# Will this change to a Trainium2 kernel pass its check?

The kernel runs 3 model parts in a row (falcon3, mt5d, qwen306) on the 8 cores of one Trainium2 chip. It is written with Tile and Bass and kept as a source tree under src/, which a build step joins into one file. The check builds it, runs it in the instruction-level simulator with the race detector on, and compares the outputs with a reference. The source before the change passes.

## The change

~~~diff
--- a/src/mt5d/memory.py
+++ b/src/mt5d/memory.py
@@ -20,8 +20,7 @@
         for j in range(6):
             mm = k.pe.matmul(b[:, 160 * m:160 * m + 160], p.wck[:, j, 128 * m:128 * m + 128], p.memT[:, j, :],
                              start=m == 0 and j == 0, stop=j == 5, skip_group_check=True)
-    p.keys_done = k.P.up(mm)
-    k.V.wait(p.keys_done)
+    k.V.wait(k.P.up(mm))
     k.V.up(k.dve.tensor_copy(p.ck[:], b[:, 0:480].rearrange("p (m n) -> p m n", m=3)))
     for t, n, dst, bank in ((0, 128, p.cv, 7), (1, 32, p.cv2, 5)):
         b = k.bank[bank]
--- a/src/schedule.py
+++ b/src/schedule.py
@@ -102,9 +102,7 @@
     down.send(k, 1)
     memory.tail(k)
     with Section(k):
-        q_load.keys(k, 0, 8)
-        q_load.front(k)
-        q_load.values(k, 0, 1)
+        q_load.keys(k, 0, 4)
         cross.first(k)
     with Section(k):
         cross.second(k)
@@ -115,7 +113,11 @@
     k.x.gather(p.h_all[:], p.hn[:].rearrange("p i n -> p (i n)"), "R p f -> S p R f")
     with Section(k):
         tables(k, GELU)
+        q_load.keys(k, 4, 8)
+        q_load.front(k)
+        q_load.values(k, 0, 1)
         reduce.add_up(k, 1, 4, k.A)
+        k.turner.run(k, 7, (5, 6, 7))
     with Section(k):
         k.w.hold_for(p.h_all)
         q_load.values(k, 1, 5)
@@ -129,7 +131,7 @@
         k.pool.memset(p.sum2[:], 0.0)
         p.zeroed = k.G.up(k.pool.memset(p.qpad[:], 0.0))
         warm(k, 5, 2)
-        k.turner.run(k, 16, (0, 1, 2, 3, 7))
+        k.turner.run(k, 9, (0, 1, 2, 3, 7))
         reduce.rows(k, (4, 6))
         k.section.uses("G", p.qpad, p.qrow, p.sum2)
     reduce.send(k)
~~~

## Review

The diff removes the attribute keys_done from memory.py and moves q_load and turner calls in schedule.py. Who else reads keys_done in src, and where are q_load, turner and their callers defined?

~~~text
$ grep -rnE 'keys_done|q_load|turner|class Section|def hold_for' src
src/schedule.py:9:from src.qwen306 import attention as q_attention, cache, config as q_config, ffn as q_ffn, load as q_load, plan as q_plan, qkv as q_qkv
src/schedule.py:105:        q_load.keys(k, 0, 8)
src/schedule.py:106:        q_load.front(k)
src/schedule.py:107:        q_load.values(k, 0, 1)
src/schedule.py:121:        q_load.values(k, 1, 5)
src/schedule.py:132:        k.turner.run(k, 16, (0, 1, 2, 3, 7))
src/schedule.py:138:        q_load.values(k, 5, 8)
src/schedule.py:139:        q_load.rest(k)
src/schedule.py:180:    k.turner = cache.Turner(k)
src/common/lines.py:21:class Section:
src/common/stream.py:23:    def hold_for(self, *tensors):
src/mt5d/memory.py:23:    p.keys_done = k.P.up(mm)
src/mt5d/memory.py:24:    k.V.wait(p.keys_done)
~~~

The grep shows keys_done at memory.py lines 23 and 24 and nowhere else in src, the turner built as cache.Turner at schedule.py:180, and Section at common/lines.py:21. What stands around the moved calls in schedule.py, and which banks and tiles are used there?

~~~text
$ cat -n src/schedule.py | sed -n '78,150p'
78	        qkv.begin(k, reduce.add_up(k, 0, 4, k.V))
79	        qkv.mask(k)
80	        down.product(k, (13,))
81	        factor = p.norm.factors(k.bank[5], p.small[0:32, 15:16])
82	        down.product(k, (14, 15))
83	        k.section.uses("VA", p.small)
84	    with Section(k):
85	        qkv.keys_values(k, factor)
86	    qkv.send(k)
87	    with Section(k):
88	        qkv.query(k, "wq", 4, factor)
89	        memory.turn(k)
90	        warm(k, 1, 2)
91	        memory.project(k)
92	    memory.send(k)
93	    with Section(k):
94	        m_attention.first(k)
95	    with Section(k):
96	        m_attention.second(k)
97	        out.add_to_x(k, "wo", 7)
98	        p.norm.begin(p.x[:], "mt5d_g_c", p.x_in, p.h)
99	        warm(k, 2, 3)
100	        qkv.query(k, "wcq", 1, sums=0)
101	        k.G.wait(p.q_in)
102	    down.send(k, 1)
103	    memory.tail(k)
104	    with Section(k):
105	        q_load.keys(k, 0, 8)
106	        q_load.front(k)
107	        q_load.values(k, 0, 1)
108	        cross.first(k)
109	    with Section(k):
110	        cross.second(k)
111	        out.add_to_x(k, "wco", 1)
112	        p.norm.begin(p.x[:], "mt5d_g_m", p.x_in)
113	        p.norm.scaled(k.bank[2], p.hn[:], (3, 3))
114	        k.section.uses("V", p.hn)
115	    k.x.gather(p.h_all[:], p.hn[:].rearrange("p i n -> p (i n)"), "R p f -> S p R f")
116	    with Section(k):
117	        tables(k, GELU)
118	        reduce.add_up(k, 1, 4, k.A)
119	    with Section(k):
120	        k.w.hold_for(p.h_all)
121	        q_load.values(k, 1, 5)
122	        m_ffn.run(k)
123	    m_ffn.send(k)
124	def qwen306(k):
125	    p = k.q
126	    with Section(k):
127	        tables(k, LN_EXP)
128	        k.pool.memset(p.qrow[:], 0.0)
129	        k.pool.memset(p.sum2[:], 0.0)
130	        p.zeroed = k.G.up(k.pool.memset(p.qpad[:], 0.0))
131	        warm(k, 5, 2)
132	        k.turner.run(k, 16, (0, 1, 2, 3, 7))
133	        reduce.rows(k, (4, 6))
134	        k.section.uses("G", p.qpad, p.qrow, p.sum2)
135	    reduce.send(k)
136	    with Section(k):
137	        k.w.hold_sent(k.m.next)
138	        q_load.values(k, 5, 8)
139	        q_load.rest(k)
140	        q_qkv.take_x(k, 4)
141	        warm(k, 7, 4)
142	        q_qkv.turn(k, *q_qkv.project(k, 5))
143	        warm(k, 7, 5)
144	        full, s2 = q_attention.scores(k)
145	        done = q_attention.rows(k, full, s2)
146	        warm(k, 5, 7)
147	        q_attention.mixed(k, done)
148	        q_ffn.parts(k, p.wo, p.mix, 2, 2, p.part[0], p.mix_in, p.w_in["wo"])
149	    q_ffn.send(k, p.sum1, p.part[0])
150	    k.is_first = k.sp.partition_id() == 0
~~~

Those lines show that the section opened at 116 calls add_up at 118 and that the old turner.run at 132 takes 16 turns in one call. From schedule.py:180 the Turner is in qwen306/cache.py: what does each turn read, write and wait on, and does a second run continue correctly?

~~~text
$ cat -n src/qwen306/cache.py | sed -n '1,60p'
1	from src.common.arena import BF16
2	class Turner:
3	    def __init__(self, k):
4	        self.next = 0
5	    def run(self, k, count, banks):
6	        p, free = k.q, {}
7	        for i in range(count):
8	            b, bank = self.next, banks[i % len(banks)]
9	            self.next += 1
10	            ps = k.bank[bank].bitcast(BF16)
11	            k.P.wait(free.get(bank), p.w_in["k_rows"][b // 2])
12	            for t in range(4):
13	                full = k.pe.transpose(ps[:, 128 * t:128 * t + 128], p.k_rows[:, b, t, :], k.c.ident[:])
14	            line, copy = (k.A, k.act.copy) if b % 5 in (1, 3) else (k.V, k.dve.tensor_copy)
15	            line.wait(k.P.up(full))
16	            free[bank] = line.up(copy(p.kT[:, b, :], ps[:, 0:512]))
17	        k.section.uses("P", p.k_rows, k.c.ident)
18	        k.section.uses("VA", p.kT, *(k.bank[i] for i in banks))
19	        return list(free.values())
~~~

The turner question stands open beside this one. From schedule.py:105 to 107 the moved calls are q_load.keys, front and values in qwen306/load.py: which tiles and queues do they issue on, and what do they wait for?

~~~text
$ cat -n src/qwen306/load.py | sed -n '1,60p'
1	def paired(k, name, source):
2	    dst = getattr(k.q, name)
3	    src = k.ins["qwen306_" + source].rearrange("(c p m) n -> p c (m n)", p=128, m=2)
4	    k.q.w_in[name] = [k.w.load(dst, dst[:].rearrange("p (c m) n -> p c (m n)", m=2), src)]
5	def plain(k, name, source):
6	    dst = getattr(k.q, name)
7	    k.q.w_in[name] = [k.w.load(dst, dst[:], k.ins["qwen306_" + source].rearrange("(k p) n -> p k n", p=128))]
8	def past(k, name, source, lo, hi):
9	    dst = getattr(k.q, name)
10	    src = k.ins[source].rearrange("b o (p t) d -> p (b o) (t d)", p=128)
11	    for h in range(lo, hi):
12	        mark = k.w.load(dst, dst[:, 2 * h:2 * h + 2].rearrange("p b t d -> p b (t d)"), src[:, 2 * h:2 * h + 2, :])
13	        k.q.w_in.setdefault(name, []).append(mark)
14	def keys(k, lo, hi):
15	    past(k, "k_rows", "qwen306_k_past", lo, hi)
16	def front(k):
17	    for n in ("wq", "wk", "wv"):
18	        paired(k, n, "w_" + n[1:])
19	def values(k, lo, hi):
20	    past(k, "v_past", "qwen306_v_past", lo, hi)
21	def rest(k):
22	    plain(k, "wo", "w_o")
23	    paired(k, "gate", "w_gate")
24	    paired(k, "up", "w_up")
25	    plain(k, "down", "w_down")
~~~

cache.py:6-18 shows that a run starts with free empty, so line 11 makes no wait on a bank at its first turn, and that ACT and DVE write p.kT; load.py:12 loads k_rows and v_past through k.w, and lines 4 and 7 load the weights. Open hazards: kT over a live tile; banks 5, 6, 7 overwritten unread; DVE or ACT order; the load order. From Section at common/lines.py:21, what waits does a Section put in, and when does uses give memory back?

~~~text
$ cat -n src/common/lines.py | sed -n '1,75p'
1	class Counter:
2	    def __init__(self, k, name):
3	        self.sem, self.n, self.base = k.tc.alloc_semaphore(name), 0, 0
4	        k.counters.append(self)
5	    def up(self, ins, by=1):
6	        ins.then_inc(self.sem, by)
7	        self.n += by
8	        return self, self.n
9	class Line(Counter):
10	    def __init__(self, k, eng, name):
11	        super().__init__(k, name)
12	        self.eng, self.seen, self.name = eng, {}, name
13	    def wait(self, *marks):
14	        for m in marks:
15	            if m is None:
16	                continue
17	            who, n = m
18	            if n > who.base and n > self.seen.get(who, 0):
19	                self.eng.wait_ge(who.sem, n - who.base)
20	                self.seen[who] = n
21	class Section:
22	    def __init__(self, k):
23	        self.k, self.done, self.rest = k, {}, {}
24	    def __enter__(self):
25	        for c in self.k.counters:
26	            c.base = c.n
27	        self.body = self.k.tc.tile_critical(done=self.done)
28	        self.body.__enter__()
29	        self.k.section = self
30	        return self
31	    def finish(self, mark, *tensors):
32	        who, n = mark
33	        self.done.setdefault((who.sem, n - who.base), []).extend(t[:] for t in tensors)
34	    def uses(self, engines, *tensors):
35	        for t in tensors:
36	            self.rest.setdefault(id(t), (t, set()))[1].update(engines)
37	    def __exit__(self, *exc):
38	        if exc[0] is None:
39	            for c in self.k.counters:
40	                if c.n > c.base:
41	                    self.finish((c, c.n))
42	            for t, engines in self.rest.values():
43	                lines = [getattr(self.k, e) for e in engines]
44	                lines = [c for c in lines if c.n > c.base]
45	                assert lines, f"no engine of {engines} has a mark here: {t.name}"
46	                for c in lines:
47	                    self.finish((c, c.n), t)
48	        self.k.section = None
49	        return self.body.__exit__(*exc)
~~~

The same hazards stand open. From cache.py:10-18 and load.py:9 the tiles are kT, k_rows and v_past: where are they placed in SBUF, by offset or by pool, and which other lines use them, h_all and hn?

~~~text
$ grep -rnE 'kT\b|k_rows|v_past|h_all|\bhn\b|memT|\bck\b|sum2' src
src/schedule.py:113:        p.norm.scaled(k.bank[2], p.hn[:], (3, 3))
src/schedule.py:114:        k.section.uses("V", p.hn)
src/schedule.py:115:    k.x.gather(p.h_all[:], p.hn[:].rearrange("p i n -> p (i n)"), "R p f -> S p R f")
src/schedule.py:120:        k.w.hold_for(p.h_all)
src/schedule.py:129:        k.pool.memset(p.sum2[:], 0.0)
src/schedule.py:134:        k.section.uses("G", p.qpad, p.qrow, p.sum2)
src/schedule.py:167:    k.x.to_first(p.sum2[:], lambda r: p.sum2[:, r, :], p.part[1][:])
src/schedule.py:169:        y2 = q_ffn.total(k, p.sum2, 3, p.y2T)
src/schedule.py:181:    into = (*f.mix_all, *f.x1_all, f.ssq_all, f.x1_own, *f.part_in, m.k_all, *m.v_all, m.ck_all, m.cv_all, m.h_all, m.part_in, m.next_in, q.sum1, q.sum2)
src/qwen306/plan.py:7:        self.v_past = B.take("q_v_past", [128, 16, 4, 128], BF16, (F_FFN2 + 1, Q_ATT))
src/qwen306/plan.py:8:        self.k_rows = B.take("q_k_rows", [128, 16, 4, 128], BF16, (F_FFN2 + 1, Q_QKV))
src/qwen306/plan.py:9:        self.kT = a.region("C", 16).take("q_kT", [128, 16, 512], BF16, (M_SELF, Q_ATT))
src/qwen306/plan.py:14:        self.sum2 = a.region("B0", 29.5).take("q_sum2", [128, 8, 128], BF16, (M_CO, Q_OUT))
src/qwen306/attention.py:12:            mm = k.pe.matmul(b[32 * j:32 * j + 32, :], p.qpad[:, 4 * j + i, :], p.kT[:, 4 * j + i, :], start=i == 0, stop=i == 3)
src/qwen306/attention.py:16:    k.section.uses("P", p.qrow, p.k, p.qpad, p.kT)
src/qwen306/attention.py:45:        k.P.wait(p.w_in["v_past"][i // 2])
src/qwen306/attention.py:47:            mm = k.pe.matmul(o[:, 2 * i:2 * i + 2], p.v_past[:, i, t, :], p.pT[:, t, 2 * i:2 * i + 2], start=False, stop=t == 3, skip_group_check=True)
src/qwen306/attention.py:50:    k.section.uses("P", p.p, p.pT, p.v, p.v_past, p.mix, c.ident)
src/qwen306/cache.py:11:            k.P.wait(free.get(bank), p.w_in["k_rows"][b // 2])
src/qwen306/cache.py:13:                full = k.pe.transpose(ps[:, 128 * t:128 * t + 128], p.k_rows[:, b, t, :], k.c.ident[:])
src/qwen306/cache.py:16:            free[bank] = line.up(copy(p.kT[:, b, :], ps[:, 0:512]))
src/qwen306/cache.py:17:        k.section.uses("P", p.k_rows, k.c.ident)
src/qwen306/cache.py:18:        k.section.uses("VA", p.kT, *(k.bank[i] for i in banks))
src/qwen306/load.py:15:    past(k, "k_rows", "qwen306_k_past", lo, hi)
src/qwen306/load.py:20:    past(k, "v_past", "qwen306_v_past", lo, hi)
src/common/shards.py:17:        "qwen306_k_past": (None, ALL, None, None), "qwen306_v_past": (None, ALL, None, None),
src/mt5d/plan.py:8:        self.memT = D.take("m_memT", [128, 6, 160], BF16, (F_FFN, M_QKV))
src/mt5d/plan.py:12:        self.ck = X.take("m_ck", [128, 3, 160], BF16, (M_QKV, M_SELF))
src/mt5d/plan.py:29:        self.h_all = B.take("m_h_all", [128, 8, 144], BF16, (M_CO, M_FFN))
src/mt5d/plan.py:52:        self.hn = E.take("m_hn", [128, 6, 24], BF16, (M_CO, M_FFN))
src/mt5d/memory.py:5:    p.memT_in = []
src/mt5d/memory.py:12:        p.memT_in.append(line.up(copy(p.memT[:, :, 128 * t:128 * t + n], b[:, 0:6 * n].rearrange("p (j n) -> p j n", j=6))))
src/mt5d/memory.py:13:    k.section.uses("P", p.mem, p.memT, c.ident)
src/mt5d/memory.py:17:    k.P.wait(*p.memT_in, *p.w_in["wck"], *p.w_in["wcv"])
src/mt5d/memory.py:21:            mm = k.pe.matmul(b[:, 160 * m:160 * m + 160], p.wck[:, j, 128 * m:128 * m + 128], p.memT[:, j, :],
src/mt5d/memory.py:25:    k.V.up(k.dve.tensor_copy(p.ck[:], b[:, 0:480].rearrange("p (m n) -> p m n", m=3)))
src/mt5d/memory.py:29:            mm = k.pe.matmul(b[0:n, 0:384], p.memT[:, j, 128 * t:128 * t + n], p.wcv[:, j, :], start=j == 0, stop=j == 5)
src/mt5d/memory.py:32:    k.section.uses("P", p.wck, p.wcv, p.memT)
src/mt5d/memory.py:33:    k.section.uses("VA", p.ck, p.cv, p.cv2, k.bank[5], k.bank[6], k.bank[7])
src/mt5d/memory.py:36:    k.x.gather(p.ck_all[:], p.ck[:].rearrange("p m n -> p (m n)"), "R p f -> S p R f")
(42 lines in all)
~~~

lines.py:18-19 skips a wait on a mark at or below the section's base, and 37-47 list a tensor given to uses at the last marks of the engines named there. kT lies in region C, and k_rows is taken through the handle B. The new GELU section both loads and turns k_rows, so cache.py:17 may release it at the P mark. From hold_for at common/stream.py:23, does k.w.load add the load's own mark for its destination?

~~~text
$ cat -n src/common/stream.py | sed -n '1,60p'
1	from src.common.lines import Counter
2	DEPTH = 6
3	class Stream:
4	    def __init__(self, k):
5	        self.k, self.line = k, k.S
6	        self.slots = [Counter(k, f"w{i}") for i in range(DEPTH)]
7	        self.depth, self.marks = 4, []
8	    def load(self, tensor, dst, src):
9	        slot = self.slots[len(self.marks) % DEPTH]
10	        self.line.wait((slot, slot.n))
11	        if len(self.marks) >= self.depth:
12	            self.line.wait(self.marks[-self.depth])
13	        mark = slot.up(self.line.eng.dma_start(out=dst, in_=src), 16)
14	        self.marks.append(mark)
15	        self.k.section.finish(mark, tensor)
16	        return mark
17	    def hold(self, *marks):
18	        self.line.wait(*marks)
19	    def hold_sent(self, tensor):
20	        sp = self.line.eng
21	        sp.clobber_nop([sp.lower_ap(tensor[:])])
22	        self.k.section.uses("P", tensor)
23	    def hold_for(self, *tensors):
24	        sp = self.line.eng
25	        sp.keepalive_nop([sp.lower_ap(t[:]) for t in tensors])
26	        self.k.section.uses("P", *tensors)
27	class Batch:
28	    def __init__(self, k, name, engine):
29	        self.k, self.count, self.tensors, self.engine = k, Counter(k, name), {}, engine
30	    def load(self, tensor, dst, src):
31	        self.count.up(self.engine.dma_start(out=dst, in_=src), 16)
32	        self.tensors[id(tensor)] = tensor
33	    def close(self):
34	        mark = (self.count, self.count.n)
35	        self.k.section.finish(mark, *self.tensors.values())
36	        return mark
~~~

Still open: banks 5 to 7, kT, and the release of k_rows. The stages M_SELF and M_CO and the handles B, D, E and X stand in the mt5d/plan.py lines of the last grep: which tiles are placed there, at which offsets and for how long, beside kT in region C and beside k_rows and v_past?

~~~text
$ cat -n src/mt5d/plan.py | sed -n '1,65p'
1	from src.common.arena import BF16, F32
2	from src.common.stages import F_DOWN2, F_FFN, F_FFN2, M_CO, M_CROSS, M_FFN, M_MID, M_OUT, M_QKV, M_SELF, Q_ATT, Q_QKV
3	class Plan:
4	    def __init__(self, a):
5	        self.w_in = {}
6	        D = a.region("D")
7	        self.mem = D.take("m_mem", [128, 2, 768], BF16, (F_FFN, M_QKV))
8	        self.memT = D.take("m_memT", [128, 6, 160], BF16, (F_FFN, M_QKV))
9	        self.wck = D.take("m_wck", [128, 6, 384], BF16, (F_FFN, M_QKV))
10	        self.wcv = D.take("m_wcv", [128, 6, 384], BF16, (F_FFN, M_QKV))
11	        X = a.region("X")
12	        self.ck = X.take("m_ck", [128, 3, 160], BF16, (M_QKV, M_SELF))
13	        self.cv = X.take("m_cv", [128, 384], BF16, (M_QKV, M_SELF))
14	        self.cv2 = X.take("m_cv2", [32, 384], BF16, (M_QKV, M_SELF))
15	        C = a.region("C")
16	        self.ck_all = C.take("m_ck_all", [128, 8, 480], BF16, (M_SELF, M_CROSS))
17	        self.cv_all = C.take("m_cv_all", [128, 8, 384], BF16, (M_SELF, M_CROSS))
18	        self.cv_tail = C.take("m_cv_tail", [128, 768], BF16, (M_SELF, M_CROSS))
19	        A = a.region("A")
20	        for n, last in (("wq", M_QKV), ("wk", M_QKV), ("wv", M_QKV), ("wo", M_MID), ("wcq", M_MID)):
21	            setattr(self, n, A.take("m_" + n, [128, 6, 768], BF16, (F_FFN, last)))
22	        B = a.region("B0")
23	        self.wco = B.take("m_wco", [128, 6, 768], BF16, (F_FFN2, M_CO))
24	        self.gate = B.take("m_gate", [128, 6, 256], BF16, (F_FFN2, M_FFN))
25	        self.up = B.take("m_up", [128, 6, 256], BF16, (F_FFN2, M_FFN))
26	        self.down = B.take("m_down", [128, 2, 768], BF16, (F_FFN2, M_FFN))
27	        self.k_all = B.take("m_k_all", [128, 8, 144], BF16, (M_QKV, M_SELF))
28	        self.v_all = [B.take(f"m_v_all{u}", [96, 768], BF16, (M_QKV, M_SELF)) for u in range(2)]
29	        self.h_all = B.take("m_h_all", [128, 8, 144], BF16, (M_CO, M_FFN))
30	        self.part_in = B.take("m_part_in", [128, 8, 144], BF16, (M_FFN, Q_ATT))
31	        self.next_in = B.take("m_next_in", [128, 8, 96], BF16, (M_FFN, Q_QKV))
32	        S = a.region("S", 4, 4)
33	        live = (F_DOWN2, Q_ATT)
34	        self.x = S.take("m_x", [128, 6, 32], F32, live)
35	        self.h = S.take("m_h", [128, 6, 32], BF16, live)
36	        self.hg = S.take("m_hg", [128, 6, 32], F32, live)
37	        self.sq = S.take("m_sq", [128, 6, 32], BF16, live)
38	        self.r = S.take("m_r", [128, 32], F32, live)
39	        self.q = S.take("m_q", [128, 6, 32], BF16, live)
40	        self.mix = S.take("m_mix", [128, 6, 32], BF16, live)
41	        self.mask = S.take("m_mask", [128, 192], BF16, live)
42	        self.small = S.take("m_small", [128, 16], F32, live)
43	        S = a.region("S", 13, 8)
44	        self.k = S.take("m_k", [128, 6, 24], BF16, (M_QKV, M_SELF))
45	        self.v = S.take("m_v", [32, 768], BF16, (M_QKV, M_SELF))
46	        self.p = [S.take(f"m_p{i}", [128, 192], BF16, (M_SELF, M_SELF)) for i in range(3)]
47	        self.pT = [S.take(f"m_pT{i}", [96, 2, 128], BF16, (M_SELF, M_SELF)) for i in range(3)]
48	        S = a.region("S", 13, 8)
49	        self.cp = [S.take(f"m_cp{i}", [128, 640], BF16, (M_CROSS, M_CROSS)) for i in range(3)]
50	        self.cpT = [S.take(f"m_cpT{i}", [128, 5, 128], BF16, (M_CROSS, M_CROSS)) for i in range(3)]
51	        E = a.region("E", 8, 8)
52	        self.hn = E.take("m_hn", [128, 6, 24], BF16, (M_CO, M_FFN))
53	        self.hid = E.take("m_hid", [128, 2, 192], BF16, (M_FFN, M_FFN))
54	        self.g = [E.take(f"m_g{i}", [128, 192], F32, (M_FFN, M_FFN)) for i in range(2)]
55	        self.part = E.take("m_part", [128, 8, 6, 24], BF16, (M_FFN, Q_ATT))
56	        self.next = E.take("m_next", [128, 6, 16], BF16, (M_FFN, Q_ATT))
57	        self.y1T = E.take("m_y1T", [128, 6, 24], BF16, (M_OUT, Q_ATT))
58	        self.y1r = E.take("m_y1r", [24, 768], BF16, (M_OUT, Q_ATT))
~~~

stream.py:13-15 adds each load's own slot mark for its tensor, so the done map holds the loads of k_rows too; mt5d/plan.py:15-18 takes 7680 BF16 elements per partition, 15360 bytes, which fits below kT if its 16 counts KB from the start of C, likely so. From the grep, kT is taken at qwen306/plan.py:9: which other tiles of that model lie in C or B0?

~~~text
$ cat -n src/qwen306/plan.py | sed -n '1,50p'
1	from src.common.arena import BF16, F32
2	from src.common.stages import F_FFN2, M_CO, M_SELF, Q_ATT, Q_FFN, Q_OUT, Q_QKV
3	class Plan:
4	    def __init__(self, a):
5	        self.w_in = {}
6	        B = a.region("B1")
7	        self.v_past = B.take("q_v_past", [128, 16, 4, 128], BF16, (F_FFN2 + 1, Q_ATT))
8	        self.k_rows = B.take("q_k_rows", [128, 16, 4, 128], BF16, (F_FFN2 + 1, Q_QKV))
9	        self.kT = a.region("C", 16).take("q_kT", [128, 16, 512], BF16, (M_SELF, Q_ATT))
10	        D = a.region("D")
11	        self.gate = D.take("q_gate", [128, 8, 384], BF16, (M_SELF, Q_FFN))
12	        self.up = D.take("q_up", [128, 8, 384], BF16, (M_SELF, Q_FFN))
13	        self.sum1 = a.region("X").take("q_sum1", [128, 8, 128], BF16, (M_CO, Q_OUT))
14	        self.sum2 = a.region("B0", 29.5).take("q_sum2", [128, 8, 128], BF16, (M_CO, Q_OUT))
15	        A = a.region("A")
16	        late = (M_SELF, Q_OUT)
17	        self.wq = A.take("q_wq", [128, 8, 256], BF16, late)
18	        self.wk = A.take("q_wk", [128, 8, 128], BF16, late)
19	        self.wv = A.take("q_wv", [128, 8, 128], BF16, late)
20	        self.wo = A.take("q_wo", [128, 2, 1024], BF16, late)
21	        self.down = A.take("q_down", [128, 3, 1024], BF16, late)
22	        E = a.region("E", 0, 8)
23	        live = (M_CO, Q_OUT)
24	        self.qpad = E.take("q_qpad", [128, 16, 32], BF16, live)
25	        self.qrow = E.take("q_qrow", [128, 4, 32], BF16, live)
26	        self.x = E.take("q_x", [128, 8, 16], F32, live)
27	        self.x0 = E.take("q_x0", [128, 8, 16], BF16, live)
28	        self.h = E.take("q_h", [128, 8, 16], BF16, live)
29	        self.hg = E.take("q_hg", [128, 8, 16], F32, live)
30	        self.sq = E.take("q_sq", [128, 8, 16], BF16, live)
31	        self.r = E.take("q_r", [128, 16], F32, live)
32	        self.col = E.take("q_col", [16, 1], F32, live)
33	        self.u, self.usq, self.ur, self.t = (E.take("q_" + n, [128, 48], F32, live) for n in ("u", "usq", "ur", "t"))
34	        self.q = E.take("q_q", [128, 16, 2], BF16, live)
35	        self.k = E.take("q_k", [128, 16], BF16, live)
36	        self.v = E.take("q_v", [16, 128], BF16, live)
37	        self.s2 = E.take("q_s2", [128, 16], F32, live)
38	        self.small = E.take("q_small", [128, 8], F32, live)
39	        self.p = E.take("q_p", [128, 528], BF16, live)
40	        self.pT = E.take("q_pT", [128, 5, 32], BF16, live)
41	        self.mix = E.take("q_mix", [128, 2, 16], BF16, live)
42	        self.part = [E.take(f"q_part{i}", [128, 128], BF16, live) for i in range(2)]
43	        self.g = E.take("q_g", [128, 2, 48], F32, live)
44	        self.act = E.take("q_act", [128, 48], F32, live)
45	        self.hid = E.take("q_hid", [128, 3, 16], BF16, live)
46	        S = a.region("S", 8, 5)
47	        self.y2T = S.take("q_y2T", [128, 8, 16], BF16, (Q_FFN, Q_OUT))
48	        self.y2r = S.take("q_y2r", [16, 1024], BF16, (Q_FFN, Q_OUT))
~~~

Beside the other tiles in C, the banks remain open. From schedule.py:118 and 122 the section also runs reduce.add_up with k.A and then m_ffn.run follows: which functions, in reduce and in the ffn files, use the banks, and on which line numbers are they?

~~~text
$ grep -rnE 'def (add_up|run|rows|tables|warm|begin|first|second)\b|region\("(C|B0)"|bank\[|banks\b' src
src/schedule.py:11:def tables(k, name):
src/schedule.py:81:        factor = p.norm.factors(k.bank[5], p.small[0:32, 15:16])
src/schedule.py:113:        p.norm.scaled(k.bank[2], p.hn[:], (3, 3))
src/schedule.py:160:        factor = p.norm.factors(k.bank[6])
src/schedule.py:173:def run(tc, ins, outs):
src/qwen306/plan.py:9:        self.kT = a.region("C", 16).take("q_kT", [128, 16, 512], BF16, (M_SELF, Q_ATT))
src/qwen306/plan.py:14:        self.sum2 = a.region("B0", 29.5).take("q_sum2", [128, 8, 128], BF16, (M_CO, Q_OUT))
src/qwen306/attention.py:7:    b, n = k.bank[6], k.bank[7]
src/qwen306/attention.py:19:def rows(k, full, s2):
src/qwen306/attention.py:21:    b = k.bank[6]
src/qwen306/attention.py:32:    b = k.bank[0].bitcast(BF16)
src/qwen306/attention.py:42:    o = k.bank[1]
src/qwen306/attention.py:51:    k.section.uses("AV", p.small, k.bank[0], o, k.bank[6])
src/qwen306/ffn.py:5:    b = k.bank[bank]
src/qwen306/ffn.py:15:    b = k.bank[bank]
src/qwen306/ffn.py:22:    b = k.bank[bank]
src/qwen306/ffn.py:34:def rows(k, total_in, banks):
src/qwen306/ffn.py:38:        b = k.bank[banks[h]].bitcast(BF16)
src/qwen306/ffn.py:46:    k.section.uses("VA", p.y2r, *(k.bank[i] for i in banks))
src/qwen306/cache.py:5:    def run(self, k, count, banks):
src/qwen306/cache.py:8:            b, bank = self.next, banks[i % len(banks)]
src/qwen306/cache.py:10:            ps = k.bank[bank].bitcast(BF16)
src/qwen306/cache.py:18:        k.section.uses("VA", p.kT, *(k.bank[i] for i in banks))
src/qwen306/qkv.py:6:    b = k.bank[bank]
src/qwen306/qkv.py:19:    b, v = k.bank[2], k.bank[3]
src/qwen306/qkv.py:20:    mark = p.norm.sums(k.bank[sums], column=True)
src/qwen306/qkv.py:23:    p.s_in = k.V.up(k.dve.tensor_scalar(p.r[:], k.bank[sums][:, 0:16], scale / DIM, scale * EPS, ALU.mult, ALU.add))
src/qwen306/qkv.py:25:    k.A.wait(k.A.up(k.act.activation(p.col[:], k.bank[sums][0:16, 64:65], ACT.Ln, bias=c.eps[0:16, :], scale=1.0 / DIM)))
src/qwen306/qkv.py:37:    b, n, r = k.bank[2], k.bank[4], k.bank[5]
src/qwen306/qkv.py:55:    k.A.up(k.act.activation(p.v[:], k.bank[3][0:16, 0:128], ACT.Copy, scale=p.col[:]))
src/qwen306/qkv.py:69:    k.section.uses("VA", p.u, p.ur, p.t, p.q, p.k, p.r, p.col, c.cols, c.eps, k.bank[2], k.bank[3], n, r)
src/common/products.py:7:            mm = k.pe.matmul(bank[:, at + tokens * i:at + tokens * i + tokens], w[:, j, how(i)], src[:, j, :],
src/common/products.py:12:        mm = k.pe.matmul(bank[:, 0:width], k.c.ident[:], parts(s), start=s == 0, stop=s == 7 and last is None)
src/common/products.py:14:        mm = k.pe.matmul(bank[:, 0:width], k.c.ident[:], last, start=False, stop=True)
src/common/warm.py:1:def warm(k, bank, count):
src/common/warm.py:4:        mm = k.pe.matmul(k.bank[bank][:], k.c.zero[:, 0:128], k.c.zero[:], start=True, stop=True)
src/common/warm.py:5:    k.section.uses("P", k.c.zero, k.bank[bank])
src/common/norms.py:12:    mm = k.P.up(k.pe.matmul(bank[:, 0:128], c.ones_f[:], diag[:, t, :], start=True, stop=True))
src/common/norms.py:14:    return k.A.up(k.act.copy(out, bank[:, 0:128]))
src/common/norms.py:19:    def begin(self, x, gain, after, out=None):
(128 lines in all)
~~~

qwen306/plan.py:9 and mt5d/plan.py:15-18 show kT in C from 16 on and the three cross tiles below; the bank list was cut before mt5d. Banks 5 to 7 stay open: add_up, the cross sections and the MLP are unread. In mt5d/ffn.py, called at schedule.py:122-123, which banks are written and read, and does any carry over from before line 116?

~~~text
$ cat -n src/mt5d/ffn.py | sed -n '1,60p'
1	from src.common.kernel import ACT, ALU
2	from src.common.tokens import pairs
3	def hidden(k, m):
4	    p = k.m
5	    b = (k.bank[2 * m], k.bank[2 * m + 1])
6	    k.P.wait(*p.w_in["gate"], *p.w_in["up"], *p.w_in["down"])
7	    for i, w in enumerate((p.gate, p.up)):
8	        for j in range(6):
9	            mm = k.pe.matmul(b[i][:, 0:192].rearrange("p (r n) -> p r n", r=8), w[:, j, 128 * m:128 * m + 128],
10	                             p.h_all[:, :, 24 * j:24 * j + 24], start=j == 0, stop=j == 5)
11	        if i == 0:
12	            k.A.wait(k.P.up(mm))
13	            act = k.A.up(k.act.activation(p.g[m][:], b[0][:, 0:192], ACT.Gelu_apprx_tanh))
14	    k.V.wait(k.P.up(mm), act)
15	    return k.V.up(k.dve.tensor_tensor(p.hid[:, m, :], p.g[m][:], b[1][:, 0:192], ALU.mult))
16	def run(k):
17	    p = k.m
18	    ready = [hidden(k, m) for m in range(2)]
19	    for u in range(3):
20	        b = k.bank[4 + u]
21	        for i in (2 * u, 2 * u + 1):
22	            for j in range(2):
23	                k.P.wait(ready[j])
24	                mm = k.pe.matmul(b[:, 192 * (i % 2):192 * (i % 2) + 192], p.down[:, j, pairs(i)], p.hid[:, j, :],
25	                                 start=i % 2 == 0 and j == 0, stop=j == 1, skip_group_check=True)
26	        full = k.P.up(mm)
27	        both = b[:, 0:384].rearrange("p (i s n) -> p i s n", i=2, s=8)
28	        k.V.wait(full)
29	        x = p.x[:, 2 * u:2 * u + 2, 0:16]
30	        wide = b[:, 0:384].rearrange("p (i n) -> p i n", i=2)[:, :, 0:16]
31	        nxt = k.V.up(k.dve.scalar_tensor_tensor(p.next[:, 2 * u:2 * u + 2, :], x, k.c.core[:, 1:2], wide, ALU.mult, ALU.add))
32	        k.A.wait(nxt)
33	        for i in range(2):
34	            part = k.act.copy(p.part[:, :, 2 * u + i, :], both[:, i])
35	        part = k.A.up(part)
36	    k.section.finish(nxt, p.next)
37	    k.section.finish(part, p.part)
38	    k.section.uses("P", p.gate, p.up, p.down, p.h_all, p.hid)
39	    k.section.uses("VA", *p.g, p.x, k.c.core, *k.bank[0:7])
40	def send(k):
41	    p = k.m
42	    k.x.gather(p.next_in[:], p.next[:].rearrange("p i n -> p (i n)"), "R p f -> S p R f")
43	    k.x.scatter(p.part_in[:], p.part[:].rearrange("p s i n -> p s (i n)"), "R p S f -> S p R f")
~~~

In mt5d/ffn.py start is set on the first matmul into each bank, lines 9-10 and (for even i) 24-25, and line 39 releases banks 0 to 6, so that MLP carries no bank content over from line 116. Open: what the cross sections before line 116 read in banks 5 to 7 and release. From cross.first and cross.second in schedule.py, which mt5d lines use banks and which engines release them?

~~~text
$ grep -rnE 'section\.(uses|finish)|k\.bank|banks|def (first|second|add_to_x|add_up|scores|mixed|rows)|act\.copy\(|add_up' src/mt5d
src/mt5d/reduce.py:4:def run(k, banks):
src/mt5d/reduce.py:6:    b = k.bank[banks[0]]
src/mt5d/reduce.py:9:    b = k.bank[banks[1]].bitcast(BF16)
src/mt5d/reduce.py:15:    k.section.finish(k.A.up(k.act.copy(p.y1r[:].rearrange("p (c n m) -> p c m n", c=3, m=2), src)), p.y1r)
src/mt5d/reduce.py:16:    k.section.uses("P", p.part_in, p.y1T, c.ident)
src/mt5d/reduce.py:17:    k.section.uses("V", p.x, k.bank[banks[0]])
src/mt5d/reduce.py:18:    k.section.uses("A", k.bank[banks[1]])
src/mt5d/cross.py:7:def scores(k, g):
src/mt5d/cross.py:9:    b = (k.bank[2 * g], k.bank[2 * g + 1])
src/mt5d/cross.py:20:    b = (k.bank[2 * g], k.bank[2 * g + 1])
src/mt5d/cross.py:29:    b = k.bank[6 + g % 2].bitcast(BF16)
src/mt5d/cross.py:35:def first(k):
src/mt5d/cross.py:40:    k.section.uses("P", p.q, p.ck_all)
src/mt5d/cross.py:41:    k.section.uses("VA", *p.cp, p.small, *k.bank[0:6])
src/mt5d/cross.py:42:def second(k):
src/mt5d/cross.py:50:    b = k.bank[0]
src/mt5d/cross.py:59:    p.mix_in = k.A.up(k.act.copy(p.mix[:], b[:, 0:192].rearrange("p (i n) -> p i n", i=6)))
src/mt5d/cross.py:60:    k.section.uses("P", p.cv_all, p.cv_tail, *p.cp, *p.cpT, p.mix, k.c.ident)
src/mt5d/cross.py:61:    k.section.uses("VA", p.small, k.bank[0], k.bank[6], k.bank[7])
src/mt5d/memory.py:8:        b = k.bank[bank].bitcast(BF16)
src/mt5d/memory.py:13:    k.section.uses("P", p.mem, p.memT, c.ident)
src/mt5d/memory.py:14:    k.section.uses("VA", k.bank[6], k.bank[7])
src/mt5d/memory.py:18:    b = k.bank[6]
src/mt5d/memory.py:27:        b = k.bank[bank]
src/mt5d/memory.py:31:        k.A.up(k.act.copy(dst[:], b[0:n, 0:384]))
src/mt5d/memory.py:32:    k.section.uses("P", p.wck, p.wcv, p.memT)
src/mt5d/memory.py:33:    k.section.uses("VA", p.ck, p.cv, p.cv2, k.bank[5], k.bank[6], k.bank[7])
src/mt5d/attention.py:6:def scores(k, g):
src/mt5d/attention.py:8:    b = k.bank[g]
src/mt5d/attention.py:18:    rows = k.bank[g][:, 0:192]
src/mt5d/attention.py:26:    b = k.bank[3 + g].bitcast(BF16)
src/mt5d/attention.py:33:def first(k):
src/mt5d/attention.py:39:    k.section.uses("P", p.q, p.k_all, p.mask, k.c.ident)
src/mt5d/attention.py:40:    k.section.uses("VA", *p.p, p.small, *k.bank[0:3])
src/mt5d/attention.py:41:def second(k):
src/mt5d/attention.py:45:    b = k.bank[6]
src/mt5d/attention.py:54:    k.section.uses("P", *p.v_all, *p.p, *p.pT, p.mix, k.c.ident)
src/mt5d/attention.py:55:    k.section.uses("VA", *k.bank[3:7])
src/mt5d/ffn.py:5:    b = (k.bank[2 * m], k.bank[2 * m + 1])
src/mt5d/ffn.py:20:        b = k.bank[4 + u]
(64 lines in all)
~~~

The last result shows cross.py:41 and 61 releasing banks 0 to 5, then 0, 6 and 7, at ACT and DVE marks, so the sections before line 116 name the releases of banks 5 to 7. Not read: the body of reduce.add_up, the place of its input tile, the arena's overlap check and Tile's own handling of a Section. Does the check bear out that the change passes?

## Verdict

1. The change drops p.keys_done, loads k_rows in two halves, and runs 7 of 16 cache turns in the GELU section on banks 5, 6, 7. The grep found keys_done at memory.py:23-24 alone; the wait stays.
2. Turn count: cache.py:8-9 continues b, so 7 + 9 = 16. Turns b = 0 to 6 read k_rows marks b // 2 = 0 to 3, loaded by keys(0, 4) in the section of cross.first, two sections earlier.
3. Release of k_rows: lines.py:18 skips those old marks, so order between sections rests on done. stream.py:15 adds every load's mark to k_rows, beside the P mark of cache.py:17. The second half is therefore covered for the qwen306 section. Tile's entry waits were not read; likely sound.
4. Banks: the first turn on a bank has no wait on that bank inside its run. cross.py:41 and 61 release banks 5, 6, 7 at ACT and DVE marks; cache.py:18 does so for the turns. ffn.py:9-10 and 24-25 set start on the first matmul into each bank, so no content is carried over. Within a run, free orders reuse.
5. Memory: kT is declared from M_SELF at C 16 (qwen306/plan.py:9), the cross tiles at C from its start (mt5d/plan.py:15-18). Moved loads go later, inside declared spans.
6. Open: add_up's body, bank and input tile; likely bank 4, outside 5 to 7. This weighs most; likely harmless.

Forecast: passes.

## The check

~~~text
tile_stack_falcon3_mt5d_qwen306.py: 41 modules, 1740 lines
Relative error of output 0 in the simulator: 4.502e-03
Relative error of output 1 in the simulator: 7.208e-03
Relative error of output 2 in the simulator: 7.343e-03
1 passed
~~~

## What the pass rests on

The check passed with all three outputs compared. The safety seems to rest on stream.py:15, which lists each load's mark for k_rows, since the skip at lines.py:18 leaves the next section without a wait of its own. How does Tile treat the done map of tile_critical, and are semaphores cleared between sections in a way that also orders the loads?

~~~text
$ grep -rnE 'def tile_critical|done=|done:|critical.*(done|semaphore)' lib/concourse
(library or docs, not printed)
~~~

The grep pointed to tile_rust.pyi line 849 for tile_critical and its done parameter, and to line 1127 for the boundary instructions; the handling itself is not shown yet. From line 849, what is promised for a tensor listed at some marks, for one listed nowhere, and for semaphores at the end of the section?

~~~text
$ cat -n lib/concourse/tile_rust.pyi | sed -n '845,924p'
(library or docs, not printed)
~~~

tile_rust.pyi lines 849 to 855 give the signature of tile_critical alone, with no word on the done map or on the semaphores. Which pages in docs speak of tile_critical and of what happens to a tensor that the map lists at too few marks, or not at all?

~~~text
$ grep -rnE 'tile_critical|`?done=?`?.*(semaphore|critical)|omit' docs
(library or docs, not printed)
~~~

The grep pointed to docs/trainium-docs/programming-models/02-tile.md, lines 118 to 140, on critical sections and the done map. From there, does Tile take a tensor listed at one engine's mark as released at that mark alone, even when a load to it is still in flight?

~~~text
$ cat -n docs/trainium-docs/programming-models/02-tile.md | sed -n '116,165p'
(library or docs, not printed)
~~~

02-tile.md says at line 147 that a tile listed at more than one key counts as done once every one of those values has been reached, and at line 153 that with done= later code waits for a listed tile's value where it depends on how the body used that tile. The GELU section loads k_rows rows 8 to 15 while cache.py:17 lists k_rows at the PE mark. Does the pass rest on the load marks of stream.py:15 for these four loads?

In the changed kernel k_rows is both read by PE and half loaded in the GELU section. stream.py:15 lists each load's slot mark for it, beside the PE mark of cache.py:17. In the qwen306 section lines.py:18 skips the old marks, so these entries order the second half's loads before the later turns that read rows 8 to 15. With that entry dropped for loads 4 to 7 alone, Tile should take the PE mark as the end of all use of k_rows, and those transposes should race with the loads.

~~~diff
--- a/src/common/stream.py
+++ b/src/common/stream.py
@@ -12,7 +12,8 @@
             self.line.wait(self.marks[-self.depth])
         mark = slot.up(self.line.eng.dma_start(out=dst, in_=src), 16)
         self.marks.append(mark)
-        self.k.section.finish(mark, tensor)
+        if tensor is not self.k.q.k_rows or len(self.k.q.w_in.get("k_rows", [])) < 4:
+            self.k.section.finish(mark, tensor)
         return mark
     def hold(self, *marks):
         self.line.wait(*marks)
~~~

A data race on q_k_rows: the race detector names a load of rows 8 to 15 on the SP queue and a PE transpose of the second turner run, with no order between them.

~~~text
tile_stack_falcon3_mt5d_qwen306.py: 41 modules, 1741 lines
E   concourse.bass_interp.WorkerRaceCondition: Worker process crashed during simulation: 1 (exit code 1), 2 (exit code 1), 3 (exit code 1), 4 (exit code 1), 5 (exit code 1), 6 (exit code 1), 7 (exit code 1), 8 (exit code 1)
E   Worker 1 raised bass_rust.RaceCondition: Single-core race (core 0)
E   READ(timed_kernel/q_k_rows_228) without proper synchronization with prior op WRITE(timed_kernel/q_k_rows_228) that updates w1 to 160, but this READ only waited on w1 >= 144. The prior op is SDMA packets on HWDGE queue of SP (qSPDynamicHW) engines 0,1,2,3,4,5,6,7,8,9,10,11,12,13,14,15 (#56 on engine 0).
E   Prior Instruction I-2398 :  SP DMACopy wait:S[DMAHOSTGEN0_88]>=48 out=[dt.bfloat16@timed_kernel/q_k_rows_228_set+4096:[[8192, 128], [512, 2], [1, 512]]] in=[dt.bfloat16@qwen306_k_past_set+524288:[[512, 128], [65536, 2], [1, 512]]] queue=qSPDynamicHW mode=Copy oob_is_err=True cce_op=AluOpType.bypass single_packet=False ant_dge_precooked=True  update:S[w1]+=16 layer=timed_kernel
E   Current Instruction I-2571 :  PE Matmult out=[dt.bfloat16@bank1_set:[[1024, 128], [1, 128]]] in=[dt.bfloat16@timed_kernel/c_ident_96_set:[[128, 128], [1, 128]], dt.bfloat16@timed_kernel/q_k_rows_228_set+4096:[[8192, 128], [1, 128]]] start_tensor_calc=True stop_tensor_calc=True is_transpose=True tile_size=(128, 128) tile_position=(0, 0)  layer=timed_kernel
E   Prior WRITE AP: PhysicalAccessPattern(ap=[[8192, 128], [512, 2], [1, 512]], offset=4096, dtype=dt.bfloat16, dynamic_ap_info=None, memref='timed_kernel/q_k_rows_228', memsetref='timed_kernel/q_k_rows_228_set', shape_register=None, bass_ap=None)
E   Current READ AP: PhysicalAccessPattern(ap=[[8192, 128], [1, 128]], offset=4096, dtype=dt.bfloat16, dynamic_ap_info=None, memref='timed_kernel/q_k_rows_228', memsetref='timed_kernel/q_k_rows_228_set', shape_register=None, bass_ap=None)
E   Shadow view of prior WRITE:1579
E   Shadow view of current READ:763
E   Prior Instruction Traceback:
E     File "test_sim_stack_falcon3_mt5d_qwen306.py", line 1161, in test_tile_stack_falcon3_mt5d_qwen306
E       _rtest()
E     File "test_sim_stack_falcon3_mt5d_qwen306.py", line 867, in test_tile_stack_falcon3_mt5d_qwen306
E       _ret = tile_stack_falcon3_mt5d_qwen306_kernel(tc, ins, outs)
E     File "src/main.py:6, in tile_stack_falcon3_mt5d_qwen306_kernel
E       schedule__run(tc, ins, outs)
E     File "src/schedule.py:187, in schedule__run
E       schedule__mt5d(k)
E     File "src/schedule.py:116, in schedule__mt5d
E       qwen306_load__keys(k, 4, 8)
E     File "src/qwen306/load.py:15, in qwen306_load__keys
E       qwen306_load__past(k, "k_rows", "qwen306_k_past", lo, hi)
E     File "src/qwen306/load.py:12, in qwen306_load__past
E       mark = k.w.load(dst, dst[:, 2 * h:2 * h + 2].rearrange("p b t d -> p b (t d)"), src[:, 2 * h:2 * h + 2, :])
E     File "src/common/stream.py:13, in load
E       mark = slot.up(self.line.eng.dma_start(out=dst, in_=src), 16)
E   Current Instruction Traceback:
E     File "test_sim_stack_falcon3_mt5d_qwen306.py", line 1161, in test_tile_stack_falcon3_mt5d_qwen306
E       _rtest()
E     File "test_sim_stack_falcon3_mt5d_qwen306.py", line 867, in test_tile_stack_falcon3_mt5d_qwen306
E       _ret = tile_stack_falcon3_mt5d_qwen306_kernel(tc, ins, outs)
E     File "src/main.py:6, in tile_stack_falcon3_mt5d_qwen306_kernel
E       schedule__run(tc, ins, outs)
E     File "src/schedule.py:188, in schedule__run
E       schedule__qwen306(k)
E     File "src/schedule.py:134, in schedule__qwen306
E       k.turner.run(k, 9, (0, 1, 2, 3, 7))
E     File "src/qwen306/cache.py:13, in run
E       full = k.pe.transpose(ps[:, 128 * t:128 * t + 128], p.k_rows[:, b, t, :], k.c.ident[:])
E   caused by RuntimeError: in instruction I-2571: OpDebugInfo(OpDebugInfoData { op_name: None, tensorizer_id: None, filename: Some("tile_stack_falcon3_mt5d_qwen306.py"), lineno: Some(1322), bass_funcname: Some("qwen306_cache__Turner.run"), kernel_name: Some("test_tile_stack_falcon3_mt5d_qwen306:timed_kernel"), 
E   (The other workers' errors are in this exception's `raised`, and on stderr.)
1 failed
~~~

## Why

In the changed kernel the GELU section loads the second half of k_rows, and cache.py:17 lists k_rows there at PE's mark. lines.py:18-19 issues no wait for a load mark of an earlier section, so the second turner run's order behind these loads rests on stream.py:15, which enters each load's slot mark for k_rows in the section's done map. With these entries the check passed; without those of loads 4 to 7 it raised RaceCondition: a PE transpose of the second turner run had waited on w1 only to 144, while the SP load brings it to 160. The runs do not isolate bank reuse or kT's place.

Before the change and in the version that passed, each k_rows load had its slot mark listed in its section's done map; with four of these entries missing, the run raced.

Read before the verdict: src/schedule.py:78-150, src/qwen306/cache.py:1-60, src/qwen306/load.py:1-60, src/common/lines.py:1-75, src/common/stream.py:1-60, src/mt5d/plan.py:1-65, src/qwen306/plan.py:1-50, src/mt5d/ffn.py:1-60.
